# Will this change to a Trainium2 kernel pass its check?

The kernel runs 3 model parts in a row (pe, gru, lumina) on the 8 cores of one Trainium2 chip. It is written with Tile and Bass and kept as a source tree under src/, which a build step joins into one file. The check builds it, runs it in the instruction-level simulator with the race detector on, and compares the outputs with a reference. The source before the change passes.

## The change

~~~diff
--- a/src/lumina/load.py
+++ b/src/lumina/load.py
@@ -1,8 +1,9 @@
 from src.common import rope
 from src.lumina import config as c
+def cond(nc, t, ins, stream):
+    return {"cond": stream.load(nc.scalar, t["lvrow"][:, :], ins["lumina_cond"][0, :].rearrange("(c p) -> c p", p=128))}
 def modulation(nc, t, ins, stream):
-    sp = nc.sync
-    k = {"cond": stream.load(sp, t["lvrow"][:, :], ins["lumina_cond"][0, :].rearrange("(c p) -> c p", p=128))}
+    sp, k = nc.sync, {}
     k["b_mod"] = [stream.load(sp, t["bmod"][32 * n : 32 * n + 1, :], ins["lumina_b_mod"][c.W * n : c.W * n + c.W].partition_broadcast(1)) for n in range(3)]
     k["w_mod"] = [w_mod(nc, t, ins, stream, m) for m in range(2)]
     return k
--- a/src/lumina/mod.py
+++ b/src/lumina/mod.py
@@ -6,18 +6,15 @@
 ALU = mybir.AluOpType
 def turn_cond(nc, a, t, k, s, stream, tk):
     stream.need(nc.tensor, tk["cond"])
-    s.ct.up(nc.tensor.transpose(a.bank_bf(6, 12), t["lvrow"][:, :], k.ident[0:12, 0:12]))
+    s.qt.up(nc.tensor.transpose(a.bank_bf(6, 12), t["lvrow"][:, :], k.ident[0:12, 0:12]))
+def silu(nc, a, t, s):
+    s.qt.wait(nc.scalar, 1)
+    s.qs.up(nc.scalar.activation(t["condb"][:, :], a.bank_bf(6, 12), AF.Silu))
 def product(nc, a, t, s, stream, tk, chunks):
-    s.cs.wait(nc.tensor, 1)
     for ch in chunks:
         stream.need(nc.tensor, tk["w_mod"][ch // 4])
         for n in range(3):
             last = nc.tensor.matmul(a.bank(7, c.W, rows=slice(32 * n, 32 * n + 1)), lhsT=t["condb"][:, ch : ch + 1], rhs=t["w_mod"][:, ch, c.W * n : c.W * n + c.W], start=ch == 0, stop=False)
-    if ch == c.K - 1:
-        s.md.up(last)
-def silu(nc, a, t, s):
-    s.ct.wait(nc.scalar, 1)
-    s.cs.up(nc.scalar.activation(t["condb"][:, :], a.bank_bf(6, 12), AF.Silu))
 def bias(nc, a, t, s, stream, tk):
     for n in range(3):
         row = slice(32 * n, 32 * n + 1)
--- a/src/pe/attention.py
+++ b/src/pe/attention.py
@@ -1,5 +1,6 @@
 from concourse import mybir
 from src.common import attend
+from src.common.warm import warm
 from src.pe import config as c
 AF = mybir.ActivationFunctionType
 ALU = mybir.AluOpType
@@ -87,9 +88,11 @@
     v = nc.vector
     s.fm.wait(v, 5)
     s.fm.up(v.tensor_reduce(out=t["fm"][:, 5:6], in_=t["fm"][:, 0:5], axis=AX.X, op=ALU.min))
+    warm(nc, a, t, 5)
     s.fm.wait(nc.tensor, 6)
     s.ex.wait(nc.tensor, PER * len(BLOCKS))
     s.fl.up(nc.tensor.matmul(a.bank(0, 128, rows=slice(0, 1)), lhsT=t["fm"][:, 5:6], rhs=k.ident32[:, :], start=True, stop=True))
+    warm(nc, a, t, 4)
 def report(nc, a, t, s):
     v = nc.vector
     s.fl.wait(v, 1)
--- a/src/pe/back.py
+++ b/src/pe/back.py
@@ -5,41 +5,41 @@
 from src.pe import ln_m, load, proj
 def section(tc, a, t, k, ins, stream, tk):
     nc = tc.nc
-    s = Sems(tc, "pb", own="h2 mv fin", pe="vt ct md mb pj fm tr", act="vec cs", dve="pp px xa st ag fi fo hr", pool="ve rs")
+    s = Sems(tc, "pb", own="h2 mv fin", pe="vt mb pj fm tr", act="vec xc", dve="pp st ag fi fo hr", pool="ve rs")
     done = {}
     a.used.clear()
     with tc.tile_critical(name="pe_back", done=done):
-        mod.turn_cond(nc, a, t, k, s, stream, tk)
-        ln_m.vectors(nc, a, t, k, s, stream, tk)
         mod.product(nc, a, t, s, stream, tk, range(12))
         mod.bias(nc, a, t, s, stream, tk)
-        warm(nc, a, t, 8, 6)
-        proj.project(nc, a, t, s, "g")
+        ln_m.vectors(nc, a, t, k, s, stream, tk)
+        proj.seed(nc, a, t, k, s)
         proj.project(nc, a, t, s, "e")
-        warm(nc, a, t, 8, 6)
+        proj.project(nc, a, t, s, "g", 0)
         ln_m.fold_mix(nc, a, t, k, s)
+        proj.project(nc, a, t, s, "g", 1)
+        ln_m.transpose(nc, a, t, k, s, "e")
+        warm(nc, a, t, 7, 6)
         ln_m.transpose(nc, a, t, k, s, "g")
-        warm(nc, a, t, 5, 6)
-        ln_m.transpose(nc, a, t, k, s, "e")
-        mod.silu(nc, a, t, s)
+        warm(nc, a, t, 4, 6)
         ln_m.store_vectors(nc, a, t, s)
         mod.store(nc, a, t, s)
-        for own in "ge":
+        proj.keep(nc, a, t, s, "e")
+        for n in range(2):
+            proj.keep(nc, a, t, s, "g", n)
+        for own in "eg":
             ln_m.store(nc, a, t, s, nc.scalar, own)
         proj.prepare(nc, t, s, stream, tk)
-        for n in range(2):
-            proj.add(nc, a, t, s, "g", n)
-            ln_m.stats(nc, t, s, "g", n)
+        ln_m.stats(nc, a, t, s, "e")
+        ln_m.aggregate(nc, t, s, "e")
+        ln_m.stats(nc, a, t, s, "g", 0)
+        ln_m.fold_out(nc, a, t, s)
+        ln_m.normalize(nc, t, s, "e")
+        ln_m.stats(nc, a, t, s, "g", 1)
         ln_m.aggregate(nc, t, s, "g")
-        proj.add(nc, a, t, s, "e")
-        ln_m.stats(nc, t, s, "e")
-        ln_m.aggregate(nc, t, s, "e")
+        ln_m.store(nc, a, t, s, nc.vector, "e")
         ln_m.normalize(nc, t, s, "g")
-        ln_m.fold_out(nc, a, t, s)
         ln_m.store(nc, a, t, s, nc.vector, "g")
-        ln_m.normalize(nc, t, s, "e")
-        ln_m.store(nc, a, t, s, nc.vector, "e")
-        for own in "ge":
+        for own in "eg":
             ln_m.rstd(nc, t, k, s, own)
         s.pj.wait(nc.sync, 1)
         tk["w_down"] = load.down(nc, t, ins, stream, 0) + tk["w_down"]
--- a/src/pe/front.py
+++ b/src/pe/front.py
@@ -1,9 +1,10 @@
 from src.common.sems import Sems, close
 from src.common.warm import warm
 from src.lumina import load as l_load
+from src.lumina import mod
 from src.pe import attention, attention_true_max, ln_a, load, proj, qkv
 from src.pe import config as c
-PE = """H12 T0 H3 T1 H2 B K0 T2 Q0 V0 T3 V1 x0 y0 c0 c1 c2 T4 c3 c4 c5 T5 H2 K1 Q1 T6 k0 q0 T7 k1 V2 x1 T8 q1 y1 V3 T9
+PE = """H6 M H6 T0 H3 T1 H2 B K0 T2 Q0 V0 T3 V1 x0 y0 c0 c1 c2 T4 c3 c4 c5 T5 H2 K1 Q1 T6 k0 q0 T7 k1 V2 x1 T8 q1 y1 V3 T9
         h3 K2 x2 k2 H12"""
 ACT = "T0 W T1 B K0 T2 Q0 D0 V0 T3 V1 D1 c0 c1 c2 T4 y0 c3 c4 c5 T5 K1 Q1 T6 T7 V2 T8 y1 V3 T9 K2"
 DVE = """S0 G0 S1 N0 G1 A W S2 N1 G2 S3 N2 G3 S4 N3 G4 F0 x0 y0 S5 N4 G5 X0 S6 N5 G6 S7 N6 G7 S8 N7 G8 S9 N8 G9 F1 x1 y1
@@ -16,11 +17,13 @@
         yield step[0], int(step[1:] or 0)
 def section(tc, a, t, k, ins, stream):
     nc, tk = tc.nc, {}
-    s = Sems(tc, "pf", own="ws fg fin", pe="bm tr ct pj rt nr pv st2 po fl", act="be ht cd cs qb nq vv ex ln",
+    s = Sems(tc, "pf", own="ws fg fin", pe="bm tr ct pj rt nr pv st2 po fl qt", act="be ht cd cs qb nq vv ex ln qs",
              dve="fr vec st ag hr t1 qc ro sq nk kb cl fm rc nd", pool="ve rs wo")
     def pe(order):
         for op, i in steps(order):
-            if op == "T":
+            if op == "M":
+                mod.turn_cond(nc, a, t, k, s, stream, tk)
+            elif op == "T":
                 ln_a.transpose(nc, a, t, k, s, i)
             elif op == "B":
                 ln_a.biases(nc, a, t, s, stream, tk)
@@ -84,13 +87,15 @@
     a.used.clear()
     attention_true_max.expect_to_skip(tc)
     with tc.tile_critical(name="pe_front", done=done):
+        tk.update(l_load.cond(nc, t, ins, stream))
         tk.update(load.first(nc, t, ins, stream))
-        nc.scalar.preload_act_table_set("natural_log_exp_and_others")
         tk.update(load.second(nc, t, s, ins, stream, tk))
         tk.update(l_load.modulation(nc, t, ins, stream))
         for i in range(c.TILES):
             ln_a.rstd(nc, t, k, s, i)
         pe(PE)
+        mod.silu(nc, a, t, s)
+        nc.scalar.preload_act_table_set("natural_log_exp_and_others")
         act(ACT)
         dve(DVE)
         attention.programs(nc, a, t, k, s, late)
--- a/src/pe/ln_m.py
+++ b/src/pe/ln_m.py
@@ -1,10 +1,11 @@
 from concourse import mybir
 from src.common import norm
 from src.pe import config as c
-from src.pe.proj import OWN, bc
+from src.pe.proj import OWN, READY, bc, place
 AF = mybir.ActivationFunctionType
 ALU = mybir.AluOpType
 SLOT = {"g": 10, "e": 11}
+ORDER = {"e": 1, "g": 2}
 def vectors(nc, a, t, k, s, stream, tk):
     for ticket in tk["vec"]:
         stream.need(nc.tensor, ticket)
@@ -16,16 +17,16 @@
     return t["mv"][0 : OWN[own], SLOT[own], :]
 def rs(t, own):
     return t["rs"][0 : OWN[own], SLOT[own] : SLOT[own] + 1]
-def stats(nc, t, s, own, n=0):
-    s.xa.wait(nc.vector, n + 1 if own == "g" else 3)
+def stats(nc, a, t, s, own, n=0):
+    s.pj.wait(nc.vector, READY[own, n])
     raw = t["raw"][0 : OWN[own], SLOT[own] - 10, 6 * n : 6 * n + 6]
-    s.st.up(nc.vector.bn_stats(out=raw, in_=t["xb_" + own][:, 512 * n : 512 * n + 512]))
+    s.st.up(nc.vector.bn_stats(out=raw, in_=place(a, own, n)))
 def aggregate(nc, t, s, own):
     parts = 2 if own == "g" else 1
-    s.st.wait(nc.vector, 2 if own == "g" else 3)
+    s.st.wait(nc.vector, READY[own, parts - 1])
     s.ag.up(nc.vector.bn_aggr(out=mv(t, own), in_=t["raw"][0 : OWN[own], SLOT[own] - 10, 0 : 6 * parts]))
     if own == "e":
-        s.ag.wait(nc.vector, 2)
+        s.ag.wait(nc.vector, 1)
         s.fi.up(norm.fold_in(nc, mv(t, "e")))
 def fold_mix(nc, a, t, k, s):
     s.fi.wait(nc.tensor, 1)
@@ -38,24 +39,24 @@
     s.fo.up(norm.fold_out(nc, mv(t, "e")))
 def rstd(nc, t, k, s, own):
     if own == "g":
-        s.ag.wait(nc.gpsimd, 1)
+        s.ag.wait(nc.gpsimd, 2)
     else:
         s.fo.wait(nc.gpsimd, 2)
     s.rs.up(norm.rstd(nc, mv(t, own)[:, 1:2], rs(t, own), k.mhalf[0 : OWN[own], 0:1], c.EPS, s.ve, 1.0 if own == "g" else -1.0))
 def normalize(nc, t, s, own):
-    s.rs.wait(nc.vector, 1 if own == "g" else 2)
+    s.rs.wait(nc.vector, ORDER[own])
+    s.xc.wait(nc.vector, 1 if own == "e" else 3)
     s.hr.up(norm.normalize(nc, t["h2_" + own][:, :], t["xb_" + own][:, :], mv(t, own)[:, 0:1], rs(t, own)))
 def transpose(nc, a, t, k, s, own):
     h = t["h2_" + own]
+    s.hr.wait(nc.tensor, ORDER[own])
     if own == "g":
-        s.hr.wait(nc.tensor, 1)
         for ch in range(c.K):
             ps = a.bank_bf(4 + ch // 5, 96, at=128 * (ch % 5))
             last = nc.tensor.transpose(ps, h[:, 128 * ch : 128 * ch + 128], k.ident[0:96, 0:96])
             if ch in (4, 7):
                 s.tr.up(last)
     else:
-        s.hr.wait(nc.tensor, 2)
         s.fo.wait(nc.tensor, 1)
         for j in range(4):
             last = nc.tensor.transpose(a.bank_bf(3 - j // 2, 128, at=128 * (j % 2)), h[:, 128 * j : 128 * j + 128], k.ident)
@@ -70,18 +71,17 @@
 def store(nc, a, t, s, eng, own):
     on_act = eng is nc.scalar
     s.vec.wait(eng, 1)
+    s.tr.wait(eng, 2 * ORDER[own] if on_act else 2 * ORDER[own] - 1)
     if own == "g":
-        s.tr.wait(eng, 2 if on_act else 1)
         for ch in range(5, 8) if on_act else range(5):
             scale(nc, t, s, eng, ch, t["h2T"][:, ch, 0:96], a.bank_bf(4 + ch // 5, 96, at=128 * (ch % 5)))
     else:
-        s.tr.wait(eng, 4 if on_act else 3)
         for j in range(2, 4) if on_act else range(2):
             for f in range(2):
                 scale(nc, t, s, eng, 4 * f + j, t["h2T"][:, 4 * f + j, 96:160], a.bank_bf(3 - j // 2, 64, at=128 * (j % 2) + 64 * f))
 def prepare(nc, t, s):
     for own in "ge":
-        s.bb.up(nc.vector.tensor_tensor(out=t["bb_" + own][:, :], in0=bc(t, own, 2), in1=bc(t, own, 3), op=ALU.mult))
+        s.bb.up(nc.vector.tensor_tensor(out=t["bb_" + own][:, :], in0=bc(t, own, "ls_m"), in1=bc(t, own, "b_down"), op=ALU.mult))
 def residual(nc, t, s):
     s.bb.wait(nc.vector, 2)
     for own in "ge":
--- a/src/pe/load.py
+++ b/src/pe/load.py
@@ -2,7 +2,7 @@
 from src.common import rope
 from src.pe import config as c
 VECS = (("pe_g_m", 0, 8), ("pe_b_m", 8, 8), ("pe_b_up", 16, 32))
-BC = ("pe_ls_a", "pe_b_o", "pe_ls_m", "pe_b_down")
+BC = ("pe_ls_a", "pe_ls_m", "pe_b_down")
 def first(nc, t, ins, stream):
     k = {"w": [], "cs": []}
     sp, pool = nc.sync, nc.gpsimd
@@ -34,12 +34,13 @@
     k["w_o"] = [stream.load(nc.sync, t["w_o"][:, 4 * m : 4 * m + 4, :], w_o[:, 4 * m : 4 * m + 4, :]) for m in range(2)]
     for half in range(2):
         k["w_up", half] = [stream.load(nc.sync, t[f"w_up{half}"][:, 2 * m : 2 * m + 2, :], w_up[:, 2 * m : 2 * m + 2, 2048 * half : 2048 * half + 2048]) for m in range(4)]
+    k["b_o"] = stream.load(nc.sync, t["b_o"][:, :], ins["pe_b_o"][:].partition_broadcast(1))
     k["bc"] = [stream.load(nc.sync, t["bc_g"][:, j, :], ins[name][:].partition_broadcast(128)) for j, name in enumerate(BC)]
     k["bc_e"] = []
     for n in range(2):
         for ticket in k["bc"]:
             stream.need(nc.sync, ticket)
-        k["bc_e"].append(stream.load(nc.sync, t["bc_e"][64 * n : 64 * n + 64, :, :], t["bc_g"][64 * n : 64 * n + 64, :, 512 * n : 512 * n + 512]))
+        k["bc_e"].append(stream.load(nc.sync, t["bc_e"][64 * n : 64 * n + 64, :, :], t["bc_g"][64 * n : 64 * n + 64, 1:3, 512 * n : 512 * n + 512]))
     s.hr.wait(nc.sync, c.TILES)
     return k
 def down(nc, t, ins, stream, part):
--- a/src/pe/mlp.py
+++ b/src/pe/mlp.py
@@ -37,7 +37,7 @@
         s.dn.wait(nc.vector, n + 1)
         s.xm.wait(nc.vector, 2)
     tmp = t["bb_" + own][:, cols]
-    s.fy.up(nc.vector.tensor_tensor(out=tmp, in0=a.bank(2 + n if own == "g" else 6, rows=rows), in1=bc(t, own, 2)[:, cols], op=ALU.mult))
+    s.fy.up(nc.vector.tensor_tensor(out=tmp, in0=a.bank(2 + n if own == "g" else 6, rows=rows), in1=bc(t, own, "ls_m")[:, cols], op=ALU.mult))
     s.fy.wait(nc.vector, s.fy.count())
     s.y.up(nc.vector.tensor_tensor(out=t["y_" + own][:, cols], in0=t["xb_" + own][:, cols], in1=tmp, op=ALU.add))
 
--- a/src/pe/plan.py
+++ b/src/pe/plan.py
@@ -46,14 +46,16 @@
     "recv": ("D", 37376, (128, 8, 160), BF),
     "xo_g": ("D", 39936, (96, 1024), BF),
     "xo_e": ("D", 41984, (128, 512), BF),
-    "bc_g": ("D", 43008, (128, 4, 1024), BF),
-    "bc_e": ("D", 51200, (128, 4, 512), BF),
+    "bc_g": ("D", 43008, (128, 3, 1024), BF),
+    "b_o": ("D", 49152, (1, 1024), BF),
+    "bc_e": ("D", 53248, (128, 2, 512), BF),
     "xb_g": ("D", 55296, (96, 1024), F32),
     "xb_e": ("D", 59392, (128, 512), F32),
     "h2T": ("D", 61440, (128, 8, 160), BF),
     "ones": ("D", 64000, (128, 128), BF),
     "vrow": ("D", 64256, (48, 128), BF),
     "hid": ("D", 4096, (128, 32, 160), BF),
+    "lb_o": ("D", 19456, (1, 1024), BF),
     "bb_g": ("D", 19456, (96, 1024), F32),
     "bb_e": ("D", 23552, (128, 512), F32),
     "h2_g": ("D", 25600, (96, 1024), BF),
--- a/src/pe/proj.py
+++ b/src/pe/proj.py
@@ -2,8 +2,11 @@
 from src.pe import config as c
 ALU = mybir.AluOpType
 OWN = {"g": 96, "e": 128}
-def bc(t, own, j):
-    return t["bc_" + own][0 : OWN[own], j, :]
+def bc(t, own, name):
+    i = ("ls_m", "b_down").index(name)
+    return t["bc_" + own][0 : OWN[own], i + 1 if own == "g" else i, :]
+def place(a, own, n=0):
+    return a.bank(n, rows=slice(0, 96)) if own == "g" else a.bank(2)
 def fold_scale(nc, t, s, stream, tk):
     s.ro.wait(nc.gpsimd, 12)
     stream.need(nc.gpsimd, tk["bc"][0])
@@ -11,29 +14,30 @@
         stream.need(nc.gpsimd, tk["w_o"][ch // 4])
         s.wo.up(nc.gpsimd.tensor_tensor(out=t["w_o"][:, ch, :], in0=t["w_o"][:, ch, :], in1=t["bc_g"][:, 0, :], op=ALU.mult))
 def prepare(nc, t, s, stream, tk):
-    v = nc.vector
-    for ticket in tk["bc"] + tk["bc_e"]:
-        stream.need(v, ticket)
-    for i, own in enumerate("ge"):
-        tmp, xb = t["bb_" + own][:, :], t["xb_" + own][:, :]
-        s.pp.up(v.tensor_tensor(out=tmp, in0=bc(t, own, 0), in1=bc(t, own, 1), op=ALU.mult))
-        s.pp.wait(v, i + 1)
-        s.px.up(v.tensor_tensor(out=xb, in0=t["xo_" + own][:, :], in1=tmp, op=ALU.add))
-def project(nc, a, t, s, own):
-    if own == "g":
-        for n in range(2):
-            for ch in range(8):
-                last = nc.tensor.matmul(a.bank(n, rows=slice(0, 96)), lhsT=t["recv"][:, ch, 0 : c.G], rhs=t["w_o"][:, ch, 512 * n : 512 * n + 512], start=ch == 0, stop=ch == 7)
-            s.pj.up(last)
-    else:
-        for ch in range(8):
-            for n in range(2):
-                last = nc.tensor.matmul(a.bank(2, rows=slice(64 * n, 64 * n + 64)), lhsT=t["recv"][:, ch, c.G :], rhs=t["w_o"][:, ch, 512 * n : 512 * n + 512], start=ch == 0, stop=ch == 7)
-        s.pj.up(last)
-def add(nc, a, t, s, own, n=0):
-    s.pj.wait(nc.vector, n + 1 if own == "g" else 3)
-    s.px.wait(nc.vector, 1 if own == "g" else 2)
-    rows, cols = slice(0, OWN[own]), slice(512 * n, 512 * n + 512)
-    xb = t["xb_" + own][:, cols]
-    s.xa.up(nc.vector.tensor_tensor(out=xb, in0=a.bank(n if own == "g" else 2, rows=rows), in1=xb, op=ALU.add))
+    for ticket in [tk["b_o"], tk["bc"][0]]:
+        stream.need(nc.vector, ticket)
+    s.pp.up(nc.vector.tensor_tensor(out=t["lb_o"][:, :], in0=t["bc_g"][0:1, 0, :], in1=t["b_o"][:, :], op=ALU.mult))
+def seed(nc, a, t, k, s):
+    pe = nc.tensor
+    s.pp.wait(pe, 1)
+    for own, n in (("e", 0), ("g", 0), ("g", 1)):
+        m, cols = OWN[own], slice(512 * n, 512 * n + 512)
+        pe.matmul(place(a, own, n), lhsT=k.ident[0:m, 0:m], rhs=t["xo_" + own][:, cols], start=True, stop=False, skip_group_check=True)
+        if own == "g":
+            pe.matmul(place(a, own, n), lhsT=t["ones"][0:1, 0:96], rhs=t["lb_o"][:, cols], start=False, stop=False, skip_group_check=True)
+        else:
+            for f in range(2):
+                pe.matmul(a.bank(2, rows=slice(64 * f, 64 * f + 64)), lhsT=t["ones"][0:1, 0:64], rhs=t["lb_o"][:, 512 * f : 512 * f + 512], start=False, stop=False, skip_group_check=True)
+def project(nc, a, t, s, own, n=0):
+    for ch in range(8):
+        if own == "g":
+            last = nc.tensor.matmul(place(a, own, n), lhsT=t["recv"][:, ch, 0 : c.G], rhs=t["w_o"][:, ch, 512 * n : 512 * n + 512], start=False, stop=ch == 7, skip_group_check=True)
+        else:
+            for f in range(2):
+                last = nc.tensor.matmul(a.bank(2, rows=slice(64 * f, 64 * f + 64)), lhsT=t["recv"][:, ch, c.G :], rhs=t["w_o"][:, ch, 512 * f : 512 * f + 512], start=False, stop=ch == 7, skip_group_check=True)
+    s.pj.up(last)
+READY = {("e", 0): 1, ("g", 0): 2, ("g", 1): 3}
+def keep(nc, a, t, s, own, n=0):
+    s.st.wait(nc.scalar, READY[own, n])
+    s.xc.up(nc.scalar.copy(t["xb_" + own][:, 512 * n : 512 * n + 512], place(a, own, n)))
 
~~~

## Review

The diff moves the conditioning transpose and SiLU from src/pe/back.py into src/pe/front.py and rewrites the residual path in src/pe/proj.py. From the hunk of src/pe/plan.py, which places lb_o, b_o and bc_e at new offsets: which tiles share those bytes?

~~~text
$ cat -n src/pe/plan.py | sed -n '1,80p'
1	from src.common.arena import BF, F32, I32
2	PLAN = {
3	    "x": ("A", 0, (128, 10, 1024), BF),
4	    "hT": ("A", 20480, (128, 8, 1280), BF),
5	    "wraw": ("A", 40960, (128, 3, 8, 128), BF),
6	    "wqkv": ("A", 47104, (128, 3, 8, 128), BF),
7	    "hrow0": ("A", 53248, (128, 1024), BF),
8	    "hrow1": ("A", 55296, (128, 1024), BF),
9	    "hrow2": ("D", 30720, (128, 1024), BF),
10	    "qk0": ("A", 57344, (128, 2, 1280), BF),
11	    "csrow": ("A", 62464, (128, 2, 10, 32), BF),
12	    "w_down": ("A", 0, (128, 32, 1024), BF),
13	    "w_up0": ("B", 0, (128, 8, 2048), BF),
14	    "w_up1": ("B", 32768, (128, 8, 2048), BF),
15	    "w_o": ("C", 0, (128, 8, 1024), BF),
16	    "csdup": ("D", 19456, (128, 2, 10, 128), BF),
17	    "vec": ("D", 3136, (128, 48), F32),
18	    "gain": ("D", 3328, (128, 8), F32),
19	    "bqk": ("D", 3872, (128, 2), BF),
20	    "gb_a": ("D", 3424, (128, 2, 8), BF),
21	    "mv": ("D", 3456, (128, 16, 2), F32),
22	    "rs": ("D", 3584, (128, 16), F32),
23	    "beff": ("D", 3648, (128, 4), F32),
24	    "raw": ("D", 3680, (128, 2, 12), F32),
25	    "ksm": ("D", 3776, (128, 8), F32),
26	    "fm": ("D", 3808, (128, 8), F32),
27	    "flag": ("D", 3840, (1, 1), I32),
28	    "fmx": ("D", 2912, (128, 2, 3), F32),
29	    "cosT": ("D", 4096, (128, 1280), BF),
30	    "sinT": ("D", 6656, (128, 1280), BF),
31	    "QA": ("D", 9216, (128, 1280), BF),
32	    "QB": ("D", 11776, (128, 1280), BF),
33	    "KA": ("D", 28160, (128, 1280), BF),
34	    "KB": ("D", 61440, (128, 1280), BF),
35	    "V": ("D", 14336, (128, 10, 192), BF),
36	    "bvrow": ("D", 18176, (1, 128), BF),
37	    "bvraw": ("D", 18432, (1, 128), BF),
38	    "sq0": ("D", 25600, (128, 512), BF),
39	    "sq1": ("D", 26624, (128, 512), BF),
40	    "rope_tmp": ("D", 32768, (128, 2, 512), BF),
41	    "PT": ("D", 19456, (128, 3, 1024), BF),
42	    "nmx": ("D", 27648, (128, 10, 2), BF),
43	    "rc": ("D", 30720, (128, 2, 256), F32),
44	    "cl": ("D", 32768, (128, 2, 256), F32),
45	    "send": ("D", 34816, (128, 8, 160), BF),
46	    "recv": ("D", 37376, (128, 8, 160), BF),
47	    "xo_g": ("D", 39936, (96, 1024), BF),
48	    "xo_e": ("D", 41984, (128, 512), BF),
49	    "bc_g": ("D", 43008, (128, 4, 1024), BF),
50	    "bc_e": ("D", 51200, (128, 4, 512), BF),
51	    "xb_g": ("D", 55296, (96, 1024), F32),
52	    "xb_e": ("D", 59392, (128, 512), F32),
53	    "h2T": ("D", 61440, (128, 8, 160), BF),
54	    "ones": ("D", 64000, (128, 128), BF),
55	    "vrow": ("D", 64256, (48, 128), BF),
56	    "hid": ("D", 4096, (128, 32, 160), BF),
57	    "bb_g": ("D", 19456, (96, 1024), F32),
58	    "bb_e": ("D", 23552, (128, 512), F32),
59	    "h2_g": ("D", 25600, (96, 1024), BF),
60	    "h2_e": ("D", 27648, (128, 512), BF),
61	    "y_g": ("D", 28672, (96, 1024), BF),
62	    "y_e": ("D", 30720, (128, 512), BF),
63	}
~~~

src/pe/plan.py answered the placement: lb_o at D 19456 takes 2048 bytes and starts with csdup (line 16), PT (line 41) and bb_g (line 57); shrunken bc_g, b_o and bc_e fit up to xb_g at 55296. The lines did not show lvrow, condb or bmod. Line 1 imports src/common/arena.py: how does it place tiles, banks and a.used?

~~~text
$ cat -n src/common/arena.py | sed -n '1,80p'
1	from concourse import mybir
2	BF = mybir.dt.bfloat16
3	F32 = mybir.dt.float32
4	I32 = mybir.dt.int32
5	SIZE = {BF: 2, F32: 4, I32: 4}
6	REGIONS = {"A": (0, 65536), "B": (65536, 65536), "C": (131072, 16384), "D": (147456, 65344)}
7	TOTAL = 212800
8	BANK = 512
9	class Tensors(dict):
10	    def __init__(self, used):
11	        super().__init__()
12	        self.used = used
13	    def __getitem__(self, name):
14	        self.used.add(name)
15	        return super().__getitem__(name)
16	class Arena:
17	    def __init__(self, nc):
18	        self.nc = nc
19	        base = -(-nc.sbuf_base // 32) * 32
20	        self.slab = nc.alloc_sbuf_tensor("arena_slab", [128, TOTAL], mybir.dt.uint8)
21	        self.base = base
22	        self.pairs = [nc.alloc_psum_tensor(f"banks{2 * i}{2 * i + 1}", [128, 2 * BANK], F32) for i in range(4)]
23	        self.used = set()
24	        self.t = Tensors(self.used)
25	    def place(self, plan):
26	        for name, (region, offset, shape, dtype) in plan.items():
27	            start, room = REGIONS[region]
28	            size = SIZE[dtype]
29	            for n in shape[1:]:
30	                size *= n
31	            assert offset % 32 == 0 and offset + size <= room, (name, offset, size, room)
32	            assert name not in self.t, name
33	            self.t[name] = self.nc.alloc_sbuf_tensor_at(name, list(shape), dtype, offset=self.base + start + offset)
34	        return self.t
35	    def bank(self, i, cols=BANK, rows=slice(0, 128), at=0):
36	        start = BANK * (i % 2) + at
37	        assert start + cols <= 2 * BANK
38	        self.used.add(i // 2)
39	        return self.pairs[i // 2][rows, start : start + cols]
40	    def bank_bf(self, i, cols=2 * BANK, rows=slice(0, 128), at=0):
41	        return self.bank(i, cols // 2, rows, at // 2).bitcast(BF)
42	    def whole(self, *names):
43	        out = []
44	        for n in names:
45	            x = self.pairs[n] if isinstance(n, int) else dict.__getitem__(self.t, n)
46	            out.append(x[tuple(slice(None) for _ in x.shape)])
47	        return out
48	    def touched(self, *but):
49	        names = [n for n in self.used if n not in but]
50	        return self.whole(*sorted(names, key=str))
~~~

src/common/arena.py answered: lines 35-41 map bank i to half of pair i//2 and add that pair to a.used, and line 33 fixes tiles at absolute offsets. The diff's step M writes bank 6 in src/pe/front.py. What do the steps around M run, and where does each queue stand?

~~~text
$ cat -n src/pe/front.py | sed -n '1,80p'
1	from src.common.sems import Sems, close
2	from src.common.warm import warm
3	from src.lumina import load as l_load
4	from src.pe import attention, attention_true_max, ln_a, load, proj, qkv
5	from src.pe import config as c
6	PE = """H12 T0 H3 T1 H2 B K0 T2 Q0 V0 T3 V1 x0 y0 c0 c1 c2 T4 c3 c4 c5 T5 H2 K1 Q1 T6 k0 q0 T7 k1 V2 x1 T8 q1 y1 V3 T9
7	        h3 K2 x2 k2 H12"""
8	ACT = "T0 W T1 B K0 T2 Q0 D0 V0 T3 V1 D1 c0 c1 c2 T4 y0 c3 c4 c5 T5 K1 Q1 T6 T7 V2 T8 y1 V3 T9 K2"
9	DVE = """S0 G0 S1 N0 G1 A W S2 N1 G2 S3 N2 G3 S4 N3 G4 F0 x0 y0 S5 N4 G5 X0 S6 N5 G6 S7 N6 G7 S8 N7 G8 S9 N8 G9 F1 x1 y1
10	         k0 q0 N9 X1 k1 q1 x2 X2 Z k2"""
11	LATE = (("V4", "", ""), ("Q2", "V4", ""), ("", "Q2", "y2"), ("y2 q2", "", ""), ("", "y2", "q2"))
12	UNIT = {"K": lambda g: 2 * g, "Q": lambda g: 2 * g + 1}
13	NORM = {"x": "K", "y": "Q"}
14	def steps(order):
15	    for step in order.split():
16	        yield step[0], int(step[1:] or 0)
17	def section(tc, a, t, k, ins, stream):
18	    nc, tk = tc.nc, {}
19	    s = Sems(tc, "pf", own="ws fg fin", pe="bm tr ct pj rt nr pv st2 po fl", act="be ht cd cs qb nq vv ex ln",
20	             dve="fr vec st ag hr t1 qc ro sq nk kb cl fm rc nd", pool="ve rs wo")
21	    def pe(order):
22	        for op, i in steps(order):
23	            if op == "T":
24	                ln_a.transpose(nc, a, t, k, s, i)
25	            elif op == "B":
26	                ln_a.biases(nc, a, t, s, stream, tk)
27	            elif op in "Hh":
28	                s.vv.wait(nc.tensor, 4 if op == "h" else 0)
29	                warm(nc, a, t, i, 7)
30	            elif op in "xy":
31	                qkv.norms(nc, a, t, k, s, UNIT[NORM[op]](i))
32	            elif op == "c":
33	                qkv.table_block(nc, a, t, k, s, i)
34	            elif op == "V":
35	                qkv.values(nc, a, t, s, i)
36	            elif op in "KQ":
37	                qkv.project(nc, a, t, s, UNIT[op](i))
38	            else:
39	                qkv.rotate(nc, a, t, k, s, UNIT[op.upper()](i))
40	    def act(order):
41	        for op, i in steps(order):
42	            if op == "D":
43	                qkv.duplicate(nc, t, s, stream, tk, i)
44	            elif op == "W":
45	                ln_a.scale_weights(nc, t, s, stream, tk, nc.scalar, range(3))
46	            elif op == "T":
47	                ln_a.evacuate(nc, a, t, s, i)
48	            elif op == "B":
49	                ln_a.store_biases(nc, a, t, s, stream, tk)
50	            elif op == "c":
51	                qkv.store_block(nc, a, t, s, i)
52	            elif op == "V":
53	                qkv.store_values(nc, a, t, s, i)
54	            elif op == "y":
55	                qkv.store_norms(nc, a, t, s, 2 * i + 1)
56	            else:
57	                qkv.add_bias(nc, a, t, s, UNIT[op](i))
58	    def dve(order):
59	        for op, i in steps(order):
60	            if op == "S":
61	                ln_a.stats(nc, t, s, stream, tk, i)
62	            elif op == "G":
63	                ln_a.aggregate(nc, t, s, i)
64	            elif op == "N":
65	                ln_a.normalize(nc, t, s, i)
66	            elif op in "xy":
67	                qkv.square(nc, t, s, UNIT[NORM[op]](i))
68	            elif op == "X":
69	                qkv.store_norms(nc, a, t, s, 2 * i)
70	            elif op == "F":
71	                qkv.frame(nc, t, s, i)
72	            elif op == "Z":
73	                qkv.key_bound(nc, t, s)
74	            elif op == "A":
75	                ln_a.gain(nc, t, s, stream, tk)
76	            elif op == "W":
77	                ln_a.scale_weights(nc, t, s, stream, tk, nc.vector, range(3, 8))
78	            else:
79	                qkv.combine(nc, a, t, s, UNIT[op.upper()](i))
80	    def late(n):
~~~

The src/pe/front.py lines cover the front section up to line 80; the diff's src/pe/back.py consumes condb, recv and xo tiles afterwards. What stands before and after the hunk in src/pe/back.py, including what that section declares when it ends?

~~~text
$ cat -n src/pe/back.py | sed -n '1,70p'
1	from src.common.sems import Sems, close
2	from src.common.warm import warm
3	from src.lumina import load as l_load
4	from src.lumina import mod
5	from src.pe import ln_m, load, proj
6	def section(tc, a, t, k, ins, stream, tk):
7	    nc = tc.nc
8	    s = Sems(tc, "pb", own="h2 mv fin", pe="vt ct md mb pj fm tr", act="vec cs", dve="pp px xa st ag fi fo hr", pool="ve rs")
9	    done = {}
10	    a.used.clear()
11	    with tc.tile_critical(name="pe_back", done=done):
12	        mod.turn_cond(nc, a, t, k, s, stream, tk)
13	        ln_m.vectors(nc, a, t, k, s, stream, tk)
14	        mod.product(nc, a, t, s, stream, tk, range(12))
15	        mod.bias(nc, a, t, s, stream, tk)
16	        warm(nc, a, t, 8, 6)
17	        proj.project(nc, a, t, s, "g")
18	        proj.project(nc, a, t, s, "e")
19	        warm(nc, a, t, 8, 6)
20	        ln_m.fold_mix(nc, a, t, k, s)
21	        ln_m.transpose(nc, a, t, k, s, "g")
22	        warm(nc, a, t, 5, 6)
23	        ln_m.transpose(nc, a, t, k, s, "e")
24	        mod.silu(nc, a, t, s)
25	        ln_m.store_vectors(nc, a, t, s)
26	        mod.store(nc, a, t, s)
27	        for own in "ge":
28	            ln_m.store(nc, a, t, s, nc.scalar, own)
29	        proj.prepare(nc, t, s, stream, tk)
30	        for n in range(2):
31	            proj.add(nc, a, t, s, "g", n)
32	            ln_m.stats(nc, t, s, "g", n)
33	        ln_m.aggregate(nc, t, s, "g")
34	        proj.add(nc, a, t, s, "e")
35	        ln_m.stats(nc, t, s, "e")
36	        ln_m.aggregate(nc, t, s, "e")
37	        ln_m.normalize(nc, t, s, "g")
38	        ln_m.fold_out(nc, a, t, s)
39	        ln_m.store(nc, a, t, s, nc.vector, "g")
40	        ln_m.normalize(nc, t, s, "e")
41	        ln_m.store(nc, a, t, s, nc.vector, "e")
42	        for own in "ge":
43	            ln_m.rstd(nc, t, k, s, own)
44	        s.pj.wait(nc.sync, 1)
45	        tk["w_down"] = load.down(nc, t, ins, stream, 0) + tk["w_down"]
46	        s.pj.wait(nc.sync, 3)
47	        tk |= l_load.projections(nc, t, ins, stream)
48	        close(nc, a, s, done, "dve act pe pool", [(s.mv, ["modv", 3])], most=s.h2)
~~~

src/pe/back.py lines 12-48 showed product, projections and the close; the listing of front.py stopped at line 80, so the lines after it remain unread. From names in the diff: which bank does warm use by default, where do lvrow, condb, bmod and the md and ct counts appear, and which calls name bank 6 or 7 in src/?

~~~text
$ grep -rnE 'def warm|lvrow|condb|"bmod"|s\.md|s\.ct\.|s\.qt|s\.qs|bank(_bf)?\((6|7|i|b)\b|def bias|lb_o|"b_o"|"w_mod":|def stream|\["bc"\]' src
src/pe/proj.py:9:    stream.need(nc.gpsimd, tk["bc"][0])
src/pe/proj.py:15:    for ticket in tk["bc"] + tk["bc_e"]:
src/pe/mlp.py:32:        last = nc.tensor.matmul(a.bank(6, rows=slice(64 * n, 64 * n + 64)), lhsT=t["hid"][:, i, 96:160], rhs=t["w_down"][:, i, 512 * n : 512 * n + 512], start=i == 0, stop=i == M - 1)
src/pe/ln_a.py:9:def biases(nc, a, t, s, stream, tk):
src/pe/ln_a.py:58:    ps, h = a.bank_bf(i % 2), t[f"hrow{i % 3}"]
src/pe/ln_a.py:64:    ps = a.bank_bf(i % 2).rearrange("p (c r) -> p c r", c=c.K)
src/pe/load.py:37:    k["bc"] = [stream.load(nc.sync, t["bc_g"][:, j, :], ins[name][:].partition_broadcast(128)) for j, name in enumerate(BC)]
src/pe/load.py:40:        for ticket in k["bc"]:
src/pe/qkv.py:33:    s.ct.up(last)
src/pe/qkv.py:36:    s.ct.wait(nc.scalar, x + 1)
src/pe/qkv.py:118:        ps = a.bank(6 + v % 2, 128, at=128 * i)
src/pe/qkv.py:126:    s.vv.up(nc.scalar.copy(out, a.bank(6 + v % 2, 256).rearrange("p (n x d) -> p n x d", n=2, x=2)))
src/gru/load.py:27:def bias(nc, t, ins, stream):
src/gru/out.py:22:            last = nc.tensor.matmul(a.bank(6, c.OUT_W, rows=slice(32 * g, 32 * g + 32)), lhsT=t["glast"][:, q, :], rhs=t["gw_o"][:, q, at : at + c.OUT_W], start=q == 0, stop=q == c.K - 1, skip_group_check=True)
src/gru/out.py:40:    s.yl.up(nc.vector.tensor_tensor(out=t["gyl"][:, :], in0=a.bank(6, c.OUT_W), in1=t["gxl"][:, :], op=ALU.add))
src/common/warm.py:1:def warm(nc, a, t, n, bank=7, times=4):
src/common/arena.py:41:        return self.bank(i, cols // 2, rows, at // 2).bitcast(BF)
src/lumina/plan.py:3:    "w_mod": ("A", 0, (128, 12, 1152), BF),
src/lumina/plan.py:5:    "bmod": ("D", 64512, (65, 384), BF),
src/lumina/plan.py:6:    "lvrow": ("D", 18688, (12, 128), BF),
src/lumina/plan.py:7:    "condb": ("D", 18944, (128, 12), BF),
src/lumina/mod.py:9:    s.ct.up(nc.tensor.transpose(a.bank_bf(6, 12), t["lvrow"][:, :], k.ident[0:12, 0:12]))
src/lumina/mod.py:15:            last = nc.tensor.matmul(a.bank(7, c.W, rows=slice(32 * n, 32 * n + 1)), lhsT=t["condb"][:, ch : ch + 1], rhs=t["w_mod"][:, ch, c.W * n : c.W * n + c.W], start=ch == 0, stop=False)
src/lumina/mod.py:17:        s.md.up(last)
src/lumina/mod.py:19:    s.ct.wait(nc.scalar, 1)
src/lumina/mod.py:20:    s.cs.up(nc.scalar.activation(t["condb"][:, :], a.bank_bf(6, 12), AF.Silu))
src/lumina/mod.py:21:def bias(nc, a, t, s, stream, tk):
src/lumina/mod.py:25:        last = nc.tensor.matmul(a.bank(7, c.W, rows=row), lhsT=t["ones"][row, 0:1], rhs=t["bmod"][row, :], start=False, stop=True)
src/lumina/mod.py:31:        s.mv.up(nc.scalar.copy(t["modv"][row, :], a.bank(7, c.W, rows=row)))
src/lumina/fold.py:9:def biases(nc, a, t, s, stream, tk):
src/lumina/load.py:5:    k = {"cond": stream.load(sp, t["lvrow"][:, :], ins["lumina_cond"][0, :].rearrange("(c p) -> c p", p=128))}
src/lumina/load.py:6:    k["b_mod"] = [stream.load(sp, t["bmod"][32 * n : 32 * n + 1, :], ins["lumina_b_mod"][c.W * n : c.W * n + c.W].partition_broadcast(1)) for n in range(3)]
src/lumina/qkv.py:39:    rot = a.bank(7, 512) if n == 2 else a.bank(6, 256, at=256)
src/lumina/qkv.py:52:    rot = (a.bank(7, 512) if n == 2 else a.bank(6, 256, at=256)).rearrange("p (j q) -> p j q", j=n)
~~~

src/common/warm.py line 1 makes bank 7 the default, while src/lumina/plan.py puts condb at D 18944, clear of lb_o; src/pe/qkv.py line 118 writes banks 6 and 7 for values. The diff reorders vectors, fold_mix and transpose and swaps counts in src/pe/ln_m.py. Which banks and waits do these functions use?

~~~text
$ cat -n src/pe/ln_m.py | sed -n '1,80p'
1	from concourse import mybir
2	from src.common import norm
3	from src.pe import config as c
4	from src.pe.proj import OWN, bc
5	AF = mybir.ActivationFunctionType
6	ALU = mybir.AluOpType
7	SLOT = {"g": 10, "e": 11}
8	def vectors(nc, a, t, k, s, stream, tk):
9	    for ticket in tk["vec"]:
10	        stream.need(nc.tensor, ticket)
11	    s.vt.up(nc.tensor.transpose(a.bank_bf(3, 48, at=64), t["vrow"][:, :], k.ident[0:48, 0:48]))
12	def store_vectors(nc, a, t, s):
13	    s.vt.wait(nc.scalar, 1)
14	    s.vec.up(nc.scalar.copy(t["vec"][:, :], a.bank_bf(3, 48, at=64)))
15	def mv(t, own):
16	    return t["mv"][0 : OWN[own], SLOT[own], :]
17	def rs(t, own):
18	    return t["rs"][0 : OWN[own], SLOT[own] : SLOT[own] + 1]
19	def stats(nc, t, s, own, n=0):
20	    s.xa.wait(nc.vector, n + 1 if own == "g" else 3)
21	    raw = t["raw"][0 : OWN[own], SLOT[own] - 10, 6 * n : 6 * n + 6]
22	    s.st.up(nc.vector.bn_stats(out=raw, in_=t["xb_" + own][:, 512 * n : 512 * n + 512]))
23	def aggregate(nc, t, s, own):
24	    parts = 2 if own == "g" else 1
25	    s.st.wait(nc.vector, 2 if own == "g" else 3)
26	    s.ag.up(nc.vector.bn_aggr(out=mv(t, own), in_=t["raw"][0 : OWN[own], SLOT[own] - 10, 0 : 6 * parts]))
27	    if own == "e":
28	        s.ag.wait(nc.vector, 2)
29	        s.fi.up(norm.fold_in(nc, mv(t, "e")))
30	def fold_mix(nc, a, t, k, s):
31	    s.fi.wait(nc.tensor, 1)
32	    s.vec.wait(nc.tensor, 1)
33	    s.fm.up(norm.fold_mix(nc, a.bank(3, 2), k.mix2, mv(t, "e")))
34	def fold_out(nc, a, t, s):
35	    s.fm.wait(nc.vector, 1)
36	    s.fo.up(nc.vector.tensor_copy(mv(t, "e"), a.bank(3, 2)))
37	    s.fo.wait(nc.vector, 1)
38	    s.fo.up(norm.fold_out(nc, mv(t, "e")))
39	def rstd(nc, t, k, s, own):
40	    if own == "g":
41	        s.ag.wait(nc.gpsimd, 1)
42	    else:
43	        s.fo.wait(nc.gpsimd, 2)
44	    s.rs.up(norm.rstd(nc, mv(t, own)[:, 1:2], rs(t, own), k.mhalf[0 : OWN[own], 0:1], c.EPS, s.ve, 1.0 if own == "g" else -1.0))
45	def normalize(nc, t, s, own):
46	    s.rs.wait(nc.vector, 1 if own == "g" else 2)
47	    s.hr.up(norm.normalize(nc, t["h2_" + own][:, :], t["xb_" + own][:, :], mv(t, own)[:, 0:1], rs(t, own)))
48	def transpose(nc, a, t, k, s, own):
49	    h = t["h2_" + own]
50	    if own == "g":
51	        s.hr.wait(nc.tensor, 1)
52	        for ch in range(c.K):
53	            ps = a.bank_bf(4 + ch // 5, 96, at=128 * (ch % 5))
54	            last = nc.tensor.transpose(ps, h[:, 128 * ch : 128 * ch + 128], k.ident[0:96, 0:96])
55	            if ch in (4, 7):
56	                s.tr.up(last)
57	    else:
58	        s.hr.wait(nc.tensor, 2)
59	        s.fo.wait(nc.tensor, 1)
60	        for j in range(4):
61	            last = nc.tensor.transpose(a.bank_bf(3 - j // 2, 128, at=128 * (j % 2)), h[:, 128 * j : 128 * j + 128], k.ident)
62	            if j % 2:
63	                s.tr.up(last)
64	def scale(nc, t, s, eng, ch, out, ps):
65	    g, b = t["vec"][:, ch : ch + 1], t["vec"][:, 8 + ch : 9 + ch]
66	    if eng is nc.scalar:
67	        s.h2.up(eng.activation(out, ps, AF.Identity, bias=b, scale=g))
68	    else:
69	        s.h2.up(eng.tensor_scalar(out, ps, g, b, ALU.mult, ALU.add))
70	def store(nc, a, t, s, eng, own):
71	    on_act = eng is nc.scalar
72	    s.vec.wait(eng, 1)
73	    if own == "g":
74	        s.tr.wait(eng, 2 if on_act else 1)
75	        for ch in range(5, 8) if on_act else range(5):
76	            scale(nc, t, s, eng, ch, t["h2T"][:, ch, 0:96], a.bank_bf(4 + ch // 5, 96, at=128 * (ch % 5)))
77	    else:
78	        s.tr.wait(eng, 4 if on_act else 3)
79	        for j in range(2, 4) if on_act else range(2):
80	            for f in range(2):
~~~

src/pe/ln_m.py showed that vectors and fold_mix use bank 3, g transposes banks 4-5, e transposes banks 3 and 2; with the diff's ORDER, tr reaches 1-2 for e and 3-4 for g. The new warm calls in src/pe/attention.py default to bank 7: who still reads or writes bank 7 at that point?

~~~text
$ cat -n src/pe/attention.py | sed -n '1,80p'
1	from concourse import mybir
2	from src.common import attend
3	from src.pe import config as c
4	AF = mybir.ActivationFunctionType
5	ALU = mybir.AluOpType
6	AX = mybir.AxisListType
7	BLOCKS = (512, 0, 256, 768, 1024)
8	Q, PER = 256, 5
9	PAIRS, THREE = (6, 0, 4), 10
10	AB = ("A", "B")
11	FLOOR, UNSAFE = 2.0**-60, 2.0**-58
12	def head(h):
13	    return slice(64 * h, 64 * h + 64)
14	def pair_of(n):
15	    if n < THREE:
16	        return (0, 4)[n % 2], n - 2
17	    return PAIRS[(n - THREE) % 3], n - 3 if n > THREE else -1
18	def scores(nc, a, t, s, n):
19	    b, (pair, before) = n // PER, pair_of(n)
20	    s.ex.wait(nc.tensor, before + 1)
21	    if n == 0:
22	        s.ro.wait(nc.tensor, 10)
23	        s.nq.wait(nc.tensor, 2)
24	        s.fr.wait(nc.tensor, 3)
25	        s.ht.wait(nc.tensor, 10)
26	    if n == 1:
27	        s.t1.wait(nc.tensor, 5)
28	    if n == THREE:
29	        s.ro.wait(nc.tensor, 12)
30	        s.nq.wait(nc.tensor, 3)
31	        s.vv.wait(nc.tensor, 5)
32	    q = slice(BLOCKS[b], BLOCKS[b] + Q)
33	    for kt in range(2):
34	        j = 2 * (n % PER) + kt
35	        for h, x in enumerate(AB):
36	            last = nc.tensor.matmul(a.bank(pair + h, Q, at=Q * kt), lhsT=t["K" + x][:, 128 * j : 128 * j + 128], rhs=t["Q" + x][:, q], start=True, stop=True)
37	    s.st2.up(last)
38	def exponentials(nc, a, t, s, n):
39	    s.kb.wait(nc.scalar, 5)
40	    s.st2.wait(nc.scalar, n + 1)
41	    s.po.wait(nc.scalar, n - 2)
42	    s.ex.up(nc.scalar.activation(t["PT"][:, n % 3, :], a.bank(pair_of(n)[0], 1024), AF.Exp, bias=t["ksm"][:, 7:8], scale=c.SCALE))
43	def weigh(nc, a, t, s, n):
44	    b = n // PER
45	    s.ex.wait(nc.tensor, n + 1)
46	    if n % PER == 0:
47	        s.nd.wait(nc.tensor, 2 * b - 2)
48	        s.nk.wait(nc.tensor, 3)
49	        s.nq.wait(nc.tensor, 3 if b else 0)
50	    s.vv.wait(nc.tensor, 5 if n == PER - 1 else 4)
51	    for kt in range(2):
52	        j = 2 * (n % PER) + kt
53	        for h in range(2):
54	            last = nc.tensor.matmul(a.bank(2 + b % 2, Q, at=Q * h), lhsT=t["V"][:, j, 64 * h : 64 * h + 128], rhs=t["PT"][:, n % 3, 512 * h + Q * kt : 512 * h + Q * kt + Q],
55	                                    start=j == 0 and h == 0, stop=j == c.TILES - 1, skip_group_check=True)
56	    s.po.up(last)
57	def slots(t, b, h):
58	    at = BLOCKS[b]
59	    if at < c.FIRST:
60	        return t["send"][head(h), at // 64 : at // 64 + 4, c.G :], lambda x: x.rearrange("p (r i) -> p r i", r=4)
61	    step = (at - c.FIRST) // 128
62	    out = t["send"][head(h), :, 0 : c.G].rearrange("p r (t i) -> p t r i", t=6)[:, step : step + 2, :, :]
63	    return out, lambda x: x.rearrange("p (t r i) -> p t r i", t=2, r=8)
64	def divide(nc, a, t, k, s, b):
65	    v, bank, last = nc.vector, 2 + b % 2, b + 1 == len(BLOCKS)
66	    s.po.wait(v, PER * b + PER)
67	    cl, rc = t["cl"][:, b % 2, :], t["rc"][:, b % 2, :]
68	    for h in range(2):
69	        s.cl.up(v.tensor_scalar(cl[head(h)], a.bank(bank, Q, rows=head(1 - h), at=Q * h), FLOOR, None, ALU.max))
70	    s.cl.wait(v, 2 * b + 2)
71	    s.fm.up(v.tensor_reduce(out=t["fm"][:, b : b + 1], in_=cl, axis=AX.X, op=ALU.min))
72	    if last:
73	        s.cl.wait(nc.scalar, 2 * b + 2)
74	        s.rc.wait(nc.scalar, b - 1)
75	        s.nd.wait(nc.scalar, 2 * b - 2)
76	        s.ln.wait(nc.scalar, s.ln.up(attend.log_sums(nc, cl, rc)))
77	        s.ln.up(attend.inverse(nc, rc))
78	        cross_minimum(nc, a, t, k, s)
79	        s.ln.wait(v, 2)
80	    else:
~~~

src/pe/attention.py lines 17 and 42 and PAIRS showed that exponentials 10, 13, 16, 19 and 22 read banks 6-7 on nc.scalar; line 45 makes weigh(n) wait for ex n+1. Are the new warm calls queued on PE behind weigh(24), and which banks do divide, cross_minimum and report use after it?

~~~text
$ cat -n src/pe/attention.py | sed -n '80,150p'
80	    else:
81	        s.rc.up(v.reciprocal(rc, cl))
82	        s.rc.wait(v, b + 1)
83	    for h in range(2):
84	        out, cut = slots(t, b, h)
85	        s.nd.up(attend.weigh(nc, out, cut(a.bank(bank, Q, rows=head(h), at=Q * h)), cut(rc[head(h)])))
86	def cross_minimum(nc, a, t, k, s):
87	    v = nc.vector
88	    s.fm.wait(v, 5)
89	    s.fm.up(v.tensor_reduce(out=t["fm"][:, 5:6], in_=t["fm"][:, 0:5], axis=AX.X, op=ALU.min))
90	    s.fm.wait(nc.tensor, 6)
91	    s.ex.wait(nc.tensor, PER * len(BLOCKS))
92	    s.fl.up(nc.tensor.matmul(a.bank(0, 128, rows=slice(0, 1)), lhsT=t["fm"][:, 5:6], rhs=k.ident32[:, :], start=True, stop=True))
93	def report(nc, a, t, s):
94	    v = nc.vector
95	    s.fl.wait(v, 1)
96	    s.fm.up(v.tensor_reduce(out=t["fm"][0:1, 6:7], in_=a.bank(0, 128, rows=slice(0, 1)), axis=AX.X, op=ALU.min))
97	    s.fm.wait(v, 7)
98	    s.fg.up(v.tensor_scalar(t["flag"][:, :], t["fm"][0:1, 6:7], UNSAFE, None, ALU.is_le))
99	def programs(nc, a, t, k, s, late):
100	    steps = PER * len(BLOCKS)
101	    for n in range(2):
102	        scores(nc, a, t, s, n)
103	    for n in range(steps):
104	        if n + 2 < steps:
105	            scores(nc, a, t, s, n + 2)
106	        exponentials(nc, a, t, s, n)
107	        weigh(nc, a, t, s, n)
108	        late(n)
109	        if n % PER == PER - 1:
110	            divide(nc, a, t, k, s, n // PER)
111	    report(nc, a, t, s)
~~~

Lines 101-111 of src/pe/attention.py closed the warm hazard: divide for the last block follows weigh(24) on PE, so exponentials 22 has left bank 7. The diff drops cs.wait before product, so condb crosses the section end. From the import in src/pe/front.py: what does close in src/common/sems.py wait for and declare?

~~~text
$ cat -n src/common/sems.py | sed -n '1,80p'
1	ENGINES = {"pe": "tensor", "act": "scalar", "dve": "vector", "pool": "gpsimd"}
2	class Sem:
3	    def __init__(self, tc, name):
4	        self.sem = tc.alloc_semaphore(name)
5	        self.n = self.base = 0
6	        self.seen = {}
7	    def rebase(self):
8	        self.base = self.n
9	        return self
10	    def count(self):
11	        return self.n - self.base
12	    def up(self, inst, by=1):
13	        inst.then_inc(self.sem, by)
14	        self.n += by
15	        return self.count()
16	    def wait(self, engine, value):
17	        key = str(engine.engine)
18	        value += self.base
19	        if value > self.base and value > self.seen.get(key, 0):
20	            engine.wait_ge(self.sem, value)
21	            self.seen[key] = value
22	class Sems:
23	    banks = {}
24	    @classmethod
25	    def start(cls):
26	        cls.banks.clear()
27	    def __init__(self, tc, section, own="", **by_engine):
28	        for name in own.split():
29	            setattr(self, name, Sem(tc, f"{section}_{name}"))
30	        for engine, names in by_engine.items():
31	            bank = self.banks.setdefault(engine, [])
32	            for i, name in enumerate(names.split()):
33	                if i == len(bank):
34	                    bank.append(Sem(tc, f"{engine}_{i}"))
35	                assert not hasattr(self, name), name
36	                setattr(self, name, bank[i].rebase())
37	def close(nc, a, s, done, engines, early=(), dram=(), most=None, late=()):
38	    named = [n for _, names in early for n in names]
39	    for sem, names in early:
40	        done[(sem.sem, sem.n)] = a.whole(*names)
41	    if most:
42	        done[(most.sem, most.n)] = a.touched(*named, *late)
43	    for e in engines.split():
44	        s.fin.up(getattr(nc, ENGINES[e]).drain(fusable=True))
45	    done[(s.fin.sem, s.fin.n)] = (a.whole(*late) if most else a.touched(*named)) + list(dram)
~~~

The src/common/sems.py lines show the semaphore and close rules. The diff also puts the load of cond ahead of the front's other loads and silu ahead of act(ACT), and the lines after 80 of src/pe/front.py were not shown. What stands in the late steps, the critical section and the close there?

~~~text
$ cat -n src/pe/front.py | sed -n '80,125p'
80	    def late(n):
81	        for engine, order in zip((pe, act, dve), LATE[n] if n < len(LATE) else ()):
82	            engine(order)
83	    done = {}
84	    a.used.clear()
85	    attention_true_max.expect_to_skip(tc)
86	    with tc.tile_critical(name="pe_front", done=done):
87	        tk.update(load.first(nc, t, ins, stream))
88	        nc.scalar.preload_act_table_set("natural_log_exp_and_others")
89	        tk.update(load.second(nc, t, s, ins, stream, tk))
90	        tk.update(l_load.modulation(nc, t, ins, stream))
91	        for i in range(c.TILES):
92	            ln_a.rstd(nc, t, k, s, i)
93	        pe(PE)
94	        act(ACT)
95	        dve(DVE)
96	        attention.programs(nc, a, t, k, s, late)
97	        s.vv.wait(nc.sync, 5)
98	        s.ro.wait(nc.sync, 12)
99	        tk["w_mod"].append(l_load.w_mod(nc, t, ins, stream, 2))
100	        tk["w_down"] = load.down(nc, t, ins, stream, 1)
101	        proj.fold_scale(nc, t, s, stream, tk)
102	        close(nc, a, s, done, "dve act pe pool", [(s.fg, ["flag", "send"])])
103	    return tk
~~~

src/common/sems.py lines 12-45 showed per-engine banks of semaphores and drains at the front's end that cover touched condb and bank pair 3; src/pe/front.py lines 93-102 showed fold_scale before close. The diff keeps the first bc ticket in proj.prepare and cuts the other bc tickets and the bc_e tickets. Where else are these tickets needed, and where is xo written?

~~~text
$ grep -rnE 'bc_e|tk\["bc|class Stream|def need|def load\(|stream\.need\(|wait_ge|then_inc|"xo_|ln_m\.prepare|\.residual\(|pe\.matmul|matmul\(a\.bank\(bank' src
src/pe/proj.py:9:    stream.need(nc.gpsimd, tk["bc"][0])
src/pe/proj.py:11:        stream.need(nc.gpsimd, tk["w_o"][ch // 4])
src/pe/proj.py:15:    for ticket in tk["bc"] + tk["bc_e"]:
src/pe/proj.py:16:        stream.need(v, ticket)
src/pe/proj.py:21:        s.px.up(v.tensor_tensor(out=xb, in0=t["xo_" + own][:, :], in1=tmp, op=ALU.add))
src/pe/mlp.py:15:            stream.need(pe, ticket)
src/pe/mlp.py:19:        last = pe.matmul(ps, lhsT=t[f"w_up{half}"][:, ch, at : at + 128], rhs=t["h2T"][:, ch, :], start=ch == 0, stop=ch == c.K - 1)
src/pe/mlp.py:27:        stream.need(nc.tensor, tk["w_down"][m // 4])
src/pe/attention_true_max.py:42:                nc.tensor.matmul(a.bank(bank, Q, at=Q * h), lhsT=t["V"][:, j, 64 * h : 64 * h + 128], rhs=p[:, 512 * h + Q * kt : 512 * h + Q * kt + Q],
src/pe/plan.py:47:    "xo_g": ("D", 39936, (96, 1024), BF),
src/pe/plan.py:48:    "xo_e": ("D", 41984, (128, 512), BF),
src/pe/plan.py:50:    "bc_e": ("D", 51200, (128, 4, 512), BF),
src/pe/ln_m.py:10:        stream.need(nc.tensor, ticket)
src/pe/ln_a.py:7:    stream.need(nc.vector, tk["gb"][0])
src/pe/ln_a.py:12:        stream.need(pe, ticket)
src/pe/ln_a.py:17:            pe.matmul(a.bank(1, 1, at=m), lhsT=t["wraw"][:, m, ch, :], rhs=b_a[:, ch : ch + 1], start=ch == 0, stop=ch == c.K - 1)
src/pe/ln_a.py:20:        pe.matmul(row, lhsT=b_a[:, ch : ch + 1], rhs=t["wraw"][:, 2, ch, :], start=ch == 0, stop=False)
src/pe/ln_a.py:21:    s.bm.up(pe.matmul(row, lhsT=t["ones"][0:1, 0:1], rhs=t["bvraw"][:, :], start=False, stop=True))
src/pe/ln_a.py:24:        stream.need(nc.scalar, ticket)
src/pe/ln_a.py:32:        stream.need(eng, ticket)
src/pe/ln_a.py:40:    stream.need(nc.vector, tk["x", i])
src/pe/mlp_section.py:41:        ln_m.prepare(nc, t, s)
src/pe/mlp_section.py:42:        ln_m.residual(nc, t, s)
src/pe/load.py:25:        nc.sync.dma_start(out=t["xo_g"][16 * s : 16 * s + 16, :], in_=g[s, bass.ds(pid * 16, 16), :])
src/pe/load.py:27:        nc.sync.dma_start(out=t["xo_e"][64 * n : 64 * n + 64, :], in_=ins["pe_x"][bass.ds(pid * 64, 64), 512 * n : 512 * n + 512])
src/pe/load.py:31:        stream.need(nc.sync, ticket)
src/pe/load.py:38:    k["bc_e"] = []
src/pe/load.py:41:            stream.need(nc.sync, ticket)
src/pe/load.py:42:        k["bc_e"].append(stream.load(nc.sync, t["bc_e"][64 * n : 64 * n + 64, :, :], t["bc_g"][64 * n : 64 * n + 64, :, 512 * n : 512 * n + 512]))
src/pe/qkv.py:22:        stream.need(nc.scalar, ticket)
src/gru/drive.py:23:            stream.need(pe, ticket)
src/gru/drive.py:30:        last = pe.matmul(out, lhsT=t["gxT"][:, q, :], rhs=t["w_in"][:, q, at : at + BLOCK], start=q == 0, stop=q == c.K - 1)
src/gru/drive.py:45:        stream.need(pe, ticket)
src/gru/drive.py:50:        pe.matmul(a.bank(gate, c.W, rows(g)), lhsT=t["gsel"][:, step, :], rhs=driven(t, c.D * gate + c.W * g, c.W), start=True, stop=gate == 2, skip_group_check=True)
src/gru/drive.py:53:        stream.need(nc.tensor, ticket)
src/gru/recur.py:10:            stream.need(pe, ticket)
src/gru/recur.py:18:            last = pe.matmul(out, lhsT=t["ghT"][:, step, q, :], rhs=t["w_back"][:, q, at + c.W * g : at + c.W * g + c.W],
src/gru/section.py:57:            stream.need(nc.vector, ticket)
src/gru/out.py:9:        stream.need(nc.tensor, ticket)
src/gru/out.py:12:            last = nc.tensor.matmul(a.bank(bank, w, rows=slice(0, 64)), lhsT=t["gtr"][:, q, :], rhs=t["gw_o"][:, q, at : at + w], start=q == 0, stop=q == c.K - 1)
(67 lines in all)
~~~

Ticket reads for tk["bc_e"] appeared at src/pe/proj.py line 15 alone among the printed lines; src/pe/mlp_section.py lines 41-42 show prepare and residual without one. The grep was cut at 40 lines, so Stream and warm's operands stayed unshown. In src/common: how does Stream issue a load, reuse semaphores and meet a ticket?

~~~text
$ grep -rnE '^class |def (load|need|__init__|warm)|lane|ticket|dma_start|self\.(sems?|n|next|i|count|last|seen|slots?|busy|used|queue)\b.*=|wait_ge|then_inc|matmul\(|% ' src/common
src/common/first.py:7:    rank = core % CORES
src/common/norm.py:6:    return nc.tensor.matmul(ps, lhsT=mix, rhs=mv, start=True, stop=True)
src/common/warm.py:1:def warm(nc, a, t, n, bank=7, times=4):
src/common/warm.py:4:        nc.tensor.matmul(a.bank(bank, 128 * times).rearrange("p (n c) -> p n c", n=times), lhsT=t["ones"][:, :], rhs=ones, start=True, stop=True)
src/common/arena.py:9:class Tensors(dict):
src/common/arena.py:10:    def __init__(self, used):
src/common/arena.py:12:        self.used = used
src/common/arena.py:16:class Arena:
src/common/arena.py:17:    def __init__(self, nc):
src/common/arena.py:23:        self.used = set()
src/common/arena.py:31:            assert offset % 32 == 0 and offset + size <= room, (name, offset, size, room)
src/common/arena.py:36:        start = BANK * (i % 2) + at
src/common/stream.py:2:class Stream:
src/common/stream.py:3:    def __init__(self, tc):
src/common/stream.py:6:        self.seen = {}
src/common/stream.py:7:    def load(self, queue, out, in_):
src/common/stream.py:12:        turn, sem = ring[0] // DEPTH, ring[1][ring[0] % DEPTH]
src/common/stream.py:14:            queue.wait_ge(sem, 16 * turn)
src/common/stream.py:15:        queue.dma_start(out=out, in_=in_).then_inc(sem, 16)
src/common/stream.py:18:    def need(self, engine, ticket):
src/common/stream.py:19:        sem, value = ticket
src/common/stream.py:22:            engine.wait_ge(sem, value)
src/common/stream.py:23:            self.seen[key] = value
src/common/consts.py:14:class Consts:
src/common/consts.py:15:    def __init__(self, tc, arena):
src/common/rope.py:3:def load(stream, queue, source, csrow, j, blocks):
src/common/rope.py:4:    tickets, tile = [], 0
src/common/rope.py:7:        tickets.append(stream.load(queue, csrow[:, j, tile : tile + w, :], src))
src/common/rope.py:9:    return tickets
src/common/rope.py:14:    return nc.tensor.matmul(ps[:, n :: w] if w > 1 else ps, lhsT=dup[:, j, tile, :], rhs=ident, start=True, stop=True, skip_group_check=True)
src/common/sems.py:2:class Sem:
src/common/sems.py:3:    def __init__(self, tc, name):
src/common/sems.py:4:        self.sem = tc.alloc_semaphore(name)
src/common/sems.py:5:        self.n = self.base = 0
src/common/sems.py:6:        self.seen = {}
src/common/sems.py:13:        inst.then_inc(self.sem, by)
src/common/sems.py:14:        self.n += by
src/common/sems.py:20:            engine.wait_ge(self.sem, value)
src/common/sems.py:21:            self.seen[key] = value
src/common/sems.py:22:class Sems:
(41 lines in all)
~~~

src/common/stream.py lines 12-15 answered how loads reuse a ring: a queue waits for the older load on a slot. DEPTH, the key of the ring and whether scalar has one were not shown. warm reads ones. bc_e stays open. Does the changed kernel pass with the remaining orders intact?

## Verdict

1. The change moves the conditioning transpose and SiLU to the front section, accumulates residual and bias in PSUM, and puts e before g.
2. condb was guarded by cs. Now ACT writes it in the front, whose drains (front.py 102, sems.py 43-45) declare it before product. Its bytes at D 18944 are clear of PT and lb_o at 19456.
3. The warm calls use bank 7. They follow weigh(24), which waits for ex 25 (attention.py 45, 101-110), so exponentials 22 has left that bank.
4. pj gives e 1, g0 2, g1 3, matching READY. tr gives e 1-2, g 3-4, matching ORDER. fold_mix precedes g1 on PE and fold_out precedes stats g1 on DVE, so no cycle appears. pj 1 still follows product before w_down overwrites w_mod.
5. Transposes of e reuse bank 2 only after hr 1, and normalize e waits for xc 1, behind both readers of bank 2. normalize g waits for xc 3.
6. Open, and weighing most: proj.prepare waited for all bc and bc_e tickets on DVE; now it waits for b_o and bc[0], while mlp_section.py 41 reads bc_e. The bc loads finish before bc_e is issued on sync (load.py 40-42). DEPTH was not read; cover is likely but unproven. The result weighs toward passing.

Forecast: passes.

## The check

~~~text
tile_stack_pe_gru_lumina.py: 49 modules, 2193 lines
Relative error of output 0 in the simulator: 3.139e-03
Relative error of output 1 in the simulator: 4.559e-03
Relative error of output 2 in the simulator: 5.003e-03
1 passed
~~~

## What the pass rests on

The changed kernel passed, so the bc_e read did not fail, though the run does not show what orders it. The new hand-over of xb_g and xb_e from ACT to DVE rests on one wait in ln_m.normalize. Does the race detector report those tiles, or bank 2, when that wait is taken away?

The wait on xc in ln_m.normalize orders the copies that proj.keep makes on nc.scalar from PSUM into xb_e and xb_g before normalize reads them on nc.vector. The waits of nc.vector on rs, st and pj do not wait for keep's copies, and fold_mix's wait on vec covers an ACT instruction ahead of keep. The wait on xc also orders the copy's read of bank 2 before the e transposes overwrite that bank. Without it, nothing orders the ACT write of xb_e with the DVE read, and the race detector should report it.

~~~diff
--- a/src/pe/ln_m.py
+++ b/src/pe/ln_m.py
@@ -45,7 +45,6 @@
     s.rs.up(norm.rstd(nc, mv(t, own)[:, 1:2], rs(t, own), k.mhalf[0 : OWN[own], 0:1], c.EPS, s.ve, 1.0 if own == "g" else -1.0))
 def normalize(nc, t, s, own):
     s.rs.wait(nc.vector, ORDER[own])
-    s.xc.wait(nc.vector, 1 if own == "e" else 3)
     s.hr.up(norm.normalize(nc, t["h2_" + own][:, :], t["xb_" + own][:, :], mv(t, own)[:, 0:1], rs(t, own)))
 def transpose(nc, a, t, k, s, own):
     h = t["h2_" + own]
~~~

Data race: the detector should report RaceCondition on xb_e or xb_g between the ACT copy and the DVE normalize, or on bank 2 between that copy and a PE transpose. The build should succeed.

~~~text
tile_stack_pe_gru_lumina.py: 49 modules, 2192 lines
E   concourse.bass_interp.WorkerRaceCondition: Worker process crashed during simulation: 1 (exit code 1), 2 (exit code 1), 3 (exit code 1), 4 (exit code 1), 5 (exit code 1), 6 (exit code 1), 7 (exit code 1), 8 (exit code 1)
E   Worker 1 raised bass_rust.RaceCondition: Single-core race (core 0)
E   READ(timed_kernel/xb_e_156) without proper synchronization with prior op WRITE(timed_kernel/xb_e_156) which is Activation instruction #77, but this READ is only synchronized with Activation instructions through #73.
E   Prior Instruction I-2015 : ACT TensorCopy wait:S[dve_1]>=2 out=[dt.float32@timed_kernel/xb_e_156_set:[[512, 128], [1, 512]]] in=[dt.float32@banks23_set:[[1024, 128], [1, 512]]]  update:S[act_1]++1 layer=timed_kernel
E   Current Instruction I-2046 : DVE TensorScalarPtr wait:S[pool_1]>=11 out=[dt.bfloat16@timed_kernel/h2_e_165_set:[[512, 128], [1, 512]]] in=[dt.float32@timed_kernel/xb_e_156_set:[[512, 128], [1, 512]], dt.float32@timed_kernel/mv_124_set+22:[[32, 128], [1, 1]], dt.float32@timed_kernel/rs_125_set+11:[[16, 128], [1, 1]]] op0=AluOpType.subtract reverse0=False op1=AluOpType.mult reverse1=False apply_transpose=False is_tensor_scalar_addr=False is_scalar_tensor_tensor=False is_tensor_tensor_scan=False negate_second_output=False  update:S[dve_5]++1 layer=timed_kernel
E   Prior WRITE AP: PhysicalAccessPattern(ap=[[512, 128], [1, 512]], offset=0, dtype=dt.float32, dynamic_ap_info=None, memref='timed_kernel/xb_e_156', memsetref='timed_kernel/xb_e_156_set', shape_register=None, bass_ap=None)
E   Current READ AP: PhysicalAccessPattern(ap=[[512, 128], [1, 512]], offset=0, dtype=dt.float32, dynamic_ap_info=None, memref='timed_kernel/xb_e_156', memsetref='timed_kernel/xb_e_156_set', shape_register=None, bass_ap=None)
E   Shadow view of prior WRITE:812
E   Shadow view of current READ:812
E   Prior Instruction Traceback:
E     File "test_sim_stack_pe_gru_lumina.py", line 1161, in test_tile_stack_pe_gru_lumina
E       _rtest()
E     File "test_sim_stack_pe_gru_lumina.py", line 867, in test_tile_stack_pe_gru_lumina
E       _ret = tile_stack_pe_gru_lumina_kernel(tc, ins, outs)
E     File "src/main.py:8, in tile_stack_pe_gru_lumina_kernel
E       schedule__run(tc, ins, outs)
E     File "src/schedule.py:41, in schedule__run
E       pe_back__section(tc, a, t, k, ins, stream, tk)
E     File "src/pe/back.py:26, in pe_back__section
E       pe_proj__keep(nc, a, t, s, "e")
E     File "src/pe/proj.py:42, in pe_proj__keep
E       s.xc.up(nc.scalar.copy(t["xb_" + own][:, 512 * n : 512 * n + 512], pe_proj__place(a, own, n)))
E   Current Instruction Traceback:
E     File "test_sim_stack_pe_gru_lumina.py", line 1161, in test_tile_stack_pe_gru_lumina
E       _rtest()
E     File "test_sim_stack_pe_gru_lumina.py", line 867, in test_tile_stack_pe_gru_lumina
E       _ret = tile_stack_pe_gru_lumina_kernel(tc, ins, outs)
E     File "src/main.py:8, in tile_stack_pe_gru_lumina_kernel
E       schedule__run(tc, ins, outs)
E     File "src/schedule.py:41, in schedule__run
E       pe_back__section(tc, a, t, k, ins, stream, tk)
E     File "src/pe/back.py:36, in pe_back__section
E       pe_ln_m__normalize(nc, t, s, "e")
E     File "src/pe/ln_m.py:48, in pe_ln_m__normalize
E       s.hr.up(common_norm__normalize(nc, t["h2_" + own][:, :], t["xb_" + own][:, :], pe_ln_m__mv(t, own)[:, 0:1], pe_ln_m__rs(t, own)))
E     File "src/common/norm.py:17, in common_norm__normalize
E       return nc.vector.tensor_scalar(out, x, mean, r, common_norm__ALU.subtract, common_norm__ALU.mult)
E   caused by RuntimeError: in instruction I-2046: OpDebugInfo(OpDebugInfoData { op_name: None, tensorizer_id: None, filename: Some("tile_stack_pe_gru_lumina.py"), lineno: Some(638), bass_funcname: Some("common_norm__normalize"), kernel_name: Some("test_tile_stack_pe_gru_lumina:timed_kernel"), 
E   (The other workers' errors are in this exception's `raised`, and on stderr.)
1 failed
~~~

## Why

In the changed kernel, proj.keep (src/pe/proj.py) copies PSUM into xb_e and xb_g on ACT and raises xc. The wait on xc in normalize (src/pe/ln_m.py) puts these copies before normalize's reads of xb on DVE. With that wait removed, worker 1 raised RaceCondition on xb_e between the ACT copy and the DVE normalize; its message reports no race on xb_g or on bank 2. The runs do not isolate what orders the bc_e loads before their reads, nor what orders the moved condb write before product.

Carry away: in both passing versions a semaphore wait on DVE stood between the last write of xb_e and normalize's read of it (xa in stats before the change, xc in normalize after it), and the version without the xc wait failed.

Read before the verdict: src/pe/plan.py:1-80, src/common/arena.py:1-80, src/pe/front.py:1-80, src/pe/back.py:1-70, src/pe/ln_m.py:1-80, src/pe/attention.py:1-80, src/pe/attention.py:80-150, src/common/sems.py:1-80, src/pe/front.py:80-125.
